# Will this change to a Trainium2 kernel pass its check?

The kernel runs 3 model parts in a row (lintf, moonenc, read2) on the 8 cores of one Trainium2 chip. It is written with Tile and Bass and kept as a source tree under src/, which a build step joins into one file. The check builds it, runs it in the instruction-level simulator with the race detector on, and compares the outputs with a reference. The source before the change passes.

## The change

~~~diff
--- a/src/moonenc/loads.py
+++ b/src/moonenc/loads.py
@@ -19,6 +19,6 @@
             out[f"m.w{n}{l}"] = M.w[n][:], ins["w_" + n][l].rearrange(by_dim, b=4)
         out[f"m.up{l}"] = M.up[: C.KP], ins["w_up"][l].rearrange(by_dim, b=4)
         out[f"m.b_up{l}"] = M.up[C.KP : C.KP + 1, 3, :], ins["b_up"][l : l + 1, :]
-        out[f"m.dn{l}"] = M.dn[:], ins["w_down"][l].rearrange(by_dim, b=C.HB)
+        out[f"m.dn{l}"] = M.dn[l][:], ins["w_down"][l].rearrange(by_dim, b=C.HB)
     return out
 
--- a/src/moonenc/mlp.py
+++ b/src/moonenc/mlp.py
@@ -59,7 +59,7 @@
     m = 0
     for g, count in enumerate(C.UP):
         pe.wait_ge(T.acC, l * C.AC_C + 3 + g)
-        last = mm.chain(pe, acc, [(M.hid[:, m + n, :], M.dn[:, m + n, :]) for n in range(count)], start=False, stop=g == 2)
+        last = mm.chain(pe, acc, [(M.hid[:, m + n, :], M.dn[l][:, m + n, :]) for n in range(count)], start=False, stop=g == 2)
         m += count
     last.then_inc(T.peC, 1)
     dve.wait_ge(T.peC, l * C.PE_C + 8)
--- a/src/moonenc/plan.py
+++ b/src/moonenc/plan.py
@@ -6,7 +6,7 @@
         z = Zone(nc, "turnw", "m")
         self.w = {n: z.put("w" + n, [KP, KB, D], BF) for n in "qkvo"}
         self.up = z.put("up", [KP + 1, KB, HID], BF)
-        self.dn = z.put("dn", [P, HB, D], BF)
+        self.dn = [z.put("dn0", [P, HB, D], BF), Zone(nc, "wo", "m").put("dn1", [P, HB, D], BF)]
         self.qkvA, self.mixA = [], []
         for l, (zone, at) in enumerate((("wo", 12288), ("hid", 0))):
             z = Zone(nc, zone, "m")
--- a/src/order.py
+++ b/src/order.py
@@ -4,10 +4,10 @@
     "l.x0", "l.x1", "l.x2", "l.x3", "l.x4", "l.x5", "l.wq", "l.wk", "l.wv", "l.b_v",
     "l.b_o", "l.wo0", "l.wo1", "l.g_m", "l.b_m", "l.b_mup", "l.wu", "l.wd", "l.b_mdown",
     "m.g_a0", "m.g_m0", "m.g_a1", "m.g_m1", "m.b_dn", "m.wq0", "m.wk0", "m.wv0", "m.wo0",
-    ("lm", "land_mix", 16), "m.up0", "m.b_up0", ("lm", "land_h2", 16), "m.dn0", "r.tab0", "r.tab1",
-    ("lm", "land_p3", 16), "r.tab2", ("mm", "land_qkv0", 16), "r.tab3", "m.wq1", "m.wk1", "m.wv1",
-    ("mm", "land_mix0", 16), "r.tab4", ("mm", "peC", 2), "m.wo1", ("mm", "peC", 7), "m.up1", "m.b_up1", ("mm", "peC", 8), "m.dn1",
-    ("mm", "land_qkv1", 16), "r.tab5", "r.gate", "r.up", "r.wd", "r.g_m", "r.g_out",
+    ("lm", "land_mix", 16), "m.up0", "m.b_up0", ("lm", "land_h2", 16), "m.dn0", "r.tab0", ("lm", "land_p3", 16), "r.tab1",
+    ("mm", "land_qkv0", 16), "r.tab2", ("lm", "sent", 16 * 11), "m.dn1",
+    ("mm", "land_mix0", 16), "m.wq1", "m.wk1", "m.wv1", "r.tab3", ("mm", "peC", 2), "m.wo1", ("mm", "peC", 7), "m.up1", "m.b_up1",
+    ("mm", "land_qkv1", 16), "r.tab4", "r.tab5", "r.gate", "r.up", "r.wd", "r.g_m", "r.g_out",
 )
 N = {name: n for n, name in enumerate(EARLY + OWN + tuple(x for x in REST if isinstance(x, str)))}
 
~~~

## Review

The change moves m.dn1 into a new region of zone wo, reorders the load queue and adds a wait on the semaphore sent. Which files make up src/, so that placement and waits can be followed?

~~~text
$ wc -l src/*
    1 src/NAME
  206 src/build.py
   24 src/common/arena.py
    7 src/common/banks.py
   31 src/common/consts.py
    6 src/common/exchange.py
   13 src/common/gaps.py
   10 src/common/mm.py
    9 src/common/names.py
   13 src/common/norm.py
    5 src/common/softmax.py
   13 src/common/stream.py
    6 src/common/warm.py
   12 src/lintf/config.py
   39 src/lintf/late.py
   31 src/lintf/loads.py
   74 src/lintf/merge.py
   83 src/lintf/mix.py
   72 src/lintf/mlp.py
   72 src/lintf/norm1.py
   50 src/lintf/plan.py
   73 src/lintf/program.py
   63 src/lintf/project.py
   12 src/main.py
  102 src/moonenc/attend.py
   11 src/moonenc/config.py
   23 src/moonenc/loads.py
   66 src/moonenc/mlp.py
   34 src/moonenc/normed.py
   45 src/moonenc/plan.py
   52 src/moonenc/program.py
   44 src/moonenc/project.py
   12 src/order.py
   43 src/read2/combine.py
   15 src/read2/config.py
   38 src/read2/fill.py
   16 src/read2/loads.py
   97 src/read2/mlp.py
   58 src/read2/plan.py
   22 src/read2/program.py
  106 src/read2/readout.py
   76 src/schedule.py
 1785 total
~~~

The context of the diff in moonenc/plan.py gives qkvA0 at byte 12288 of wo. Hazards to decide: dn1 against the qkvA0 bytes, and dn1 against earlier tiles of wo. Which lintf tiles lie in wo and elsewhere?

~~~text
$ cat -n src/lintf/plan.py | sed -n '1,50p'
1	from src.common.arena import Zone
2	from src.common.names import BF, F32, P
3	class Plan:
4	    def __init__(self, nc):
5	        def zone(name):
6	            return Zone(nc, name, "l")
7	        self.x = zone("x").put("x", [P, 6, 1024], BF)
8	        self.xh = zone("hid").put("xh", [P, 3, 1024], BF)
9	        self.hT = zone("norm").put("hT", [P, 8, 768], BF)
10	        z = zone("qkv")
11	        self.wq, self.wk, self.wv = (z.put(n, [P, 8, P], BF) for n in ("wq", "wk", "wv"))
12	        self.wo = zone("wo").put("wo", [P, 8, 1024], BF)
13	        z = zone("mlp")
14	        self.wd = z.put("wd", [P, 4, 1024], BF)
15	        self.wu = z.put("wu", [P, 8, 512], BF)
16	        self.h2A = zone("x").put("h2A", [P, 3, 8, 2, 8, 16], BF)
17	        self.got = zone("norm").put("got", [P, 6, 1024], BF)
18	        self.hid = zone("hid").put("hid", [P, 4, 768], BF)
19	        self.part = zone("wo").put("part", [P, 6, 1024], BF)
20	        z = zone("keep")
21	        self.qT = z.put("qT", [P, 768], BF)
22	        self.kT = z.put("kT", [P, 768], BF)
23	        self.e = z.put("e", [P, 2, 384], F32)
24	        self.xh2 = z.put("xh2", [96, 1024], BF, at=3072)
25	        z.at = 6144
26	        self.ktok = z.put("ktok", [P, 5, P], BF)
27	        self.va = z.put("va", [P, 6, 2, 65], BF)
28	        self.A = z.put("A", [P, 2, 6, P], BF)
29	        self.state = z.put("state", [P, 5, 130], BF)
30	        self.mix = z.put("mix", [P, 6, P], BF)
31	        self.mixT = z.put("mixT", [P, 8, 6, 16], BF)
32	        self.mixA = z.put("mixA", [P, 8, 96], BF)
33	        self.xo = z.put("xo", [96, 1024], BF)
34	        self.h2 = z.put("h2", [P, 6, 8, 16], BF)
35	        z.at = 21696
36	        self.x2 = z.put("x2", [96, 1024], F32)
37	        self.y = z.put("y", [96, 1024], BF)
38	        self.st = z.put("st", [P, 2, 2, 6], F32)
39	        self.mv = z.put("mv", [P, 6, 2], F32)
40	        self.rstd = z.put("rstd", [P, 6], F32)
41	        self.nmr = z.put("nmr", [P, 3], F32)
42	        self.den = z.put("den", [P, 6, 2], F32)
43	NAMES = ("pe1", "ac1", "dv1", "po1", "pe2", "ac2", "dv2", "pe3", "ac3", "dv3", "po3", "up", "hid", "dn", "pd", "pa", "sm", "bp", "bd", "ba", "bs", "y", "ready", "sent")
44	LANDS = ("mix", "h0", "h1", "h2", "p0", "p1", "p2", "p3", "b0", "b1")
45	class Marks:
46	    def __init__(self, tc):
47	        for n in NAMES:
48	            setattr(self, n, tc.alloc_semaphore("l_" + n, fresh=n == "ready"))
49	        for n in LANDS:
50	            setattr(self, "land_" + n, tc.alloc_semaphore("l_land_" + n, fresh=True))
~~~

The tile dn1 has shape P by HB by D. What are the values of HB and D, so that the byte length of dn1 can be computed?

~~~text
$ cat -n src/moonenc/config.py | sed -n '1,11p'
1	D, HEADS, E, TILES, OWN, EPS = 416, 8, 52, 6, 96, 1e-5
2	KB, KP, HB = 4, 104, 13
3	HID = 1664
4	SCALE = 0.138675049
5	UP = (5, 5, 3)
6	ON_ACT = (1, 4)
7	GAIN = 38
8	ROW = 64
9	PE_A, AC_A, DV_A, PO_A = 5, 5, 12, 1
10	PE_B, AC_B, DV_B = 3, 1, 4
11	PE_C, AC_C, DV_C, PO_C = 8, 5, 9, 1
~~~

Another hazard is a read2 tile in wo that is written while dn1 is still read. Which zones do the read2 tiles take, and at which offsets?

~~~text
$ cat -n src/read2/plan.py | sed -n '1,58p'
1	from src.common.arena import ZONES, Zone
2	from src.common.names import BF, F32, P
3	from src.read2.config import D, GROUPS, HID, KB, KP, OWN, TILES
4	class Plan:
5	    READOUT = ("stA", "pkA", "finA", "h2T", "pr", "pT", "o", "pack", "raw", "nm", "al", "gs", "stat", "cf", "cs", "small", "wide", "mixer", "fin")
6	    def __init__(self, nc, y):
7	        z = Zone(nc, "read", "r")
8	        self.gu = z.put("gu", [KP, KB, 2 * HID], BF)
9	        self.wd = z.put("wd", [KP, 2, D], BF)
10	        self.gain = z.put("gain", [OWN, 2, D], BF)
11	        self.h1A = z.put("h1A", [P, D], BF)
12	        self.ptA = z.put("ptA", [P, D], BF)
13	        self.h2A = z.put("h2A", [P, D], BF)
14	        self.stA = z.put("stA", [OWN, 8, 2], F32)
15	        self.tab = Zone(nc, "table", "r").put("tab", [P, GROUPS * TILES, D], BF)
16	        span = sum(ZONES[n][1] for n in ("mlp", "qkv", "x", "norm"))
17	        self.tabT = Zone(nc, "mlp", "r", span=span).put("tabT", [P, GROUPS, 4, 1024], BF)
18	        z = Zone(nc, "wo", "r")
19	        self.tab4 = z.put("tab4", [P, GROUPS, 512], BF)
20	        self.pkA = z.put("pkA", [P, D], BF)
21	        self.finA = z.put("finA", [P, D], BF)
22	        self.y = y[:OWN]
23	        z = Zone(nc, "turnw", "r")
24	        self.h1 = z.put("h1", [OWN, D], BF)
25	        self.hT = z.put("hT", [KP, KB, P], BF)
26	        self.th = z.put("th", [P, HID], F32)
27	        self.hid = z.put("hid", [P, HID], BF)
28	        self.hidT = z.put("hidT", [KP, 2, P], BF)
29	        self.part = z.put("part", [P, D], BF)
30	        self.h2 = z.put("h2", [OWN, D], BF)
31	        self.h2T = z.put("h2T", [P, 5, P], BF)
32	        self.pr = z.put("pr", [P, 2, 1024], BF)
33	        self.pT = z.put("pT", [P, 2, TILES, P], BF)
34	        self.o = z.put("o", [P, 2, D // 2], F32)
35	        self.pack = z.put("pack", [P, D], BF)
36	        self.st = z.put("st", [OWN, 2, 6], F32)
37	        self.mv = z.put("mv", [OWN, 2], F32)
38	        self.ms = z.put("ms", [OWN, 1], F32)
39	        self.rstd = z.put("rstd", [OWN, 1], F32)
40	        self.raw = z.put("raw", [P, 8], F32)
41	        self.nm = z.put("nm", [P, 8], F32)
42	        self.al = z.put("al", [P, 8], F32)
43	        self.gs = z.put("gs", [P, 8], F32)
44	        self.stat = z.put("stat", [P, 2], F32)
45	        self.cf = z.put("cf", [OWN, 8], F32)
46	        self.cs = z.put("cs", [OWN, 8], F32)
47	        self.small = z.put("small", [OWN, 8], F32)
48	        self.wide = z.put("wide", [OWN, 8, OWN], BF)
49	        self.mixer = z.put("mixer", [P, OWN], BF)
50	        self.fin = z.put("fin", [OWN, D], BF)
51	NAMES = ("pe", "ac", "dv", "po", "fp", "fd", "fa", "sc", "mx", "ex", "tn", "ev", "va", "acc", "peC", "acC", "dvC", "sent")
52	LANDS = ("h1", "pt", "h2", "st", "pk", "fin", "y0", "y1")
53	class Marks:
54	    def __init__(self, tc):
55	        for n in NAMES:
56	            setattr(self, n, tc.alloc_semaphore("r_" + n))
57	        for n in LANDS:
58	            setattr(self, "land_" + n, tc.alloc_semaphore("r_land_" + n, fresh=True))
~~~

The change adds a wait for 16 times 11 on lm.sent in the SP queue, and a further hazard is a wait that cannot be met or that other increments reach. Where does src/ name sent?

~~~text
$ grep -rnE 'sent\b|exchange\.' src
src/schedule.py:39:    exchange.gather(K.pool, y0[:, :, :], K.l.y[:], K.rm.land_y0, K.rm.sent, "R p f -> S R p f")
src/schedule.py:40:    exchange.gather(K.pool, y1[:, :, :], K.m.y[:], K.rm.land_y1, K.rm.sent, "R p f -> S R p f")
src/schedule.py:73:        for mark, sends in ((K.lm.sent, 11), (K.mm.sent, 4), (K.rm.sent, 8)):
src/moonenc/project.py:44:    exchange.scatter(pool, M.qkvA[l][:], src, T.land_qkv[l], T.sent, "R (i r) S c -> S (R r) i c", r=16)
src/moonenc/plan.py:37:NAMES = ("peA", "acA", "dvA", "poA", "peB", "acB", "dvB", "sc", "mx", "ex", "tn", "evd", "eva", "va", "peC", "acC", "dvC", "poC", "vec", "sent")
src/moonenc/attend.py:78:    exchange.scatter(pool, M.mixA[l][:], M.mix[:], T.land_mix[l], T.sent, "R (S r) i e -> S (i r) R e", r=16)
src/moonenc/program.py:17:    K.pool.wait_ge(K.lm.sent, 16 * 9)
src/read2/readout.py:104:    exchange.scatter(pool, R.stA[:], R.stat[:], T.land_st, T.sent, "R (S r) c -> S r R c", r=C.OWN)
src/read2/readout.py:106:    exchange.scatter(pool, R.pkA[:], R.pack[:], T.land_pk, T.sent, "R (S r) c -> S (R r) c", r=C.OWN)
src/read2/mlp.py:32:    exchange.gather(pool, R.h1A[:], R.h1[:], T.land_h1, T.sent, "R r c -> S (R r) c")
src/read2/mlp.py:78:    exchange.scatter(pool, R.ptA[:], R.part[:], T.land_pt, T.sent, "R (S r) c -> S (R r) c", r=C.OWN)
src/read2/mlp.py:97:    exchange.gather(pool, R.h2A[:], R.h2[:], T.land_h2, T.sent, "R r c -> S (R r) c")
src/read2/plan.py:51:NAMES = ("pe", "ac", "dv", "po", "fp", "fd", "fa", "sc", "mx", "ex", "tn", "ev", "va", "acc", "peC", "acC", "dvC", "sent")
src/read2/combine.py:43:    exchange.gather(pool, R.finA[:], R.fin[:], T.land_fin, T.sent, "R r c -> S (R r) c")
src/lintf/mix.py:83:    exchange.scatter(pool, L.mixA[:], L.mixT[:].rearrange("p s i r -> p s (i r)"), M.land_mix, M.sent, "R p S f -> S p R f")
src/lintf/mlp.py:51:    exchange.scatter(pool, dst, src, getattr(M, f"land_p{p}"), M.sent, "R (S r) i c -> S (R r) i c", r=16)
src/lintf/merge.py:74:        exchange.gather(pool, dst, src, getattr(M, f"land_h{p}"), M.sent, "R p f -> S p R f")
src/lintf/plan.py:43:NAMES = ("pe1", "ac1", "dv1", "po1", "pe2", "ac2", "dv2", "pe3", "ac3", "dv3", "po3", "up", "hid", "dn", "pd", "pa", "sm", "bp", "bd", "ba", "bs", "y", "ready", "sent")
src/lintf/late.py:25:    exchange.scatter(pool, L.got[:, tiles, at], L.part[:, tiles, at], mark, M.sent, "R (S r) i c -> S (R r) i c", r=16)
src/lintf/program.py:13:    exchange.credit(K.pool, K.lm.ready, K.lm.sent)
~~~

Constants give dn1 as 13 * 416 * 2 = 10816 bytes, below qkvA0 at 12288. But read2/plan.py line 19 puts tab4 at byte 0 of wo. Who writes tab4, and after which waits?

~~~text
$ cat -n src/read2/fill.py | sed -n '1,38p'
1	from src.common import banks, gaps, mm
2	from src.common.names import AF, P
3	from src.common.stream import RING
4	from src.read2 import config as C
5	from src.order import N
6	def wait_all(K, engine, units):
7	    gaps.wait_all(engine, K.rm.fd, K.rm.fa, C.FILL, units)
8	def turns(K, units):
9	    pe, R = K.pe, K.r
10	    for u in units:
11	        g, b = (u // 4, u % 4) if u < 24 else (u - 24, 4)
12	        gaps.wait_bank(pe, K.rm.fd, K.rm.fa, C.FILL, u)
13	        load = N[f"r.tab{g}"]
14	        pe.wait_ge(K.ring[load % RING], 16 * (load // RING + 1))
15	        out = banks.half(K.pairs, C.FILL[u][0])
16	        if b < 4:
17	            pairs = [(out[:, t * P : (t + 1) * P], R.tab[:, g * C.TILES + t, b * P : (b + 1) * P]) for t in range(C.TILES)]
18	        else:
19	            pairs = [(out[64 * (t // 4) : 64 * (t // 4) + 64, (t % 4) * P : (t % 4 + 1) * P], R.tab[:, g * C.TILES + t, 512:]) for t in range(C.TILES)]
20	        mm.turn(pe, K.c.ident, pairs).then_inc(K.rm.fp, 1)
21	def out(K, units, engine):
22	    R = K.r
23	    for u in units:
24	        if C.FILL[u][1] != engine:
25	            continue
26	        g, b = (u // 4, u % 4) if u < 24 else (u - 24, 4)
27	        src = banks.half(K.pairs, C.FILL[u][0])
28	        dst, src = (R.tabT[:, C.SLOT[g], b, :], src) if b < 4 else (R.tab4[:, g, :], src[:, :512])
29	        if engine == "dve":
30	            K.dve.wait_ge(K.rm.fp, u + 1)
31	            K.dve.tensor_copy(dst, src).then_inc(K.rm.fd, 1)
32	        else:
33	            K.act.wait_ge(K.rm.fp, u + 1)
34	            K.act.activation(dst, src, AF.Copy).then_inc(K.rm.fa, 1)
35	def window(K, units):
36	    turns(K, units)
37	    out(K, units, "act")
38	    out(K, units, "dve")
~~~

The readers of dn1 and the programs that call them decide how long dn1 lives. In which order does moonenc run its phases, and where are the fill steps placed?

~~~text
$ cat -n src/moonenc/program.py | sed -n '1,52p'
1	from src.common import banks, warm
2	from src.lintf import config as LC
3	from src.lintf import late
4	from src.moonenc import attend, mlp, normed, project
5	from src.moonenc import config as C
6	from src.read2 import fill
7	from src.read2.config import WINDOWS
8	def prepare(K):
9	    K.pool.memset(K.m.hM[96:, 3, :], 1.0).then_inc(K.mm.vec, 1)
10	    for n, t in enumerate((K.m.qT, K.m.kT)):
11	        K.pool.wait_ge(K.mm.vec, 4 + n)
12	        K.pool.memset(t[:], 0.0).then_inc(K.mm.vec, 1)
13	def run(K):
14	    M, T = K.m, K.mm
15	    def spin(bank, count):
16	        warm.spin(K.pe, K.c.ident, banks.bank(K.pairs, bank), count)
17	    K.pool.wait_ge(K.lm.sent, 16 * 9)
18	    K.pool.sem_inc(T.vec, 1)
19	    for e in (K.pe, K.act, K.dve):
20	        e.wait_ge(T.vec, 7)
21	    fill.wait_all(K, K.pe, WINDOWS[0].stop)
22	    for l in range(2):
23	        K.dve.wait_ge(K.lm.y if l == 0 else T.dvC, 1 if l == 0 else C.DV_C)
24	        normed.rows(K, M.x0 if l == 0 else M.x[:], T.dvA, T.poA, l * C.PO_A, l * C.DV_A)
25	        if l == 0:
26	            late.window(K, LC.LATE_WINDOWS[0])
27	        else:
28	            fill.window(K, WINDOWS[3])
29	            spin(4, 5)
30	        normed.turned(K, M.hT, C.GAIN + 8 * l, 0, T.peA, T.acA, T.dvA, l * C.PE_A, l * C.AC_A, l * C.DV_A)
31	        spin(4, 2)
32	        project.sums(K, l)
33	        project.turn_by_position(K, l)
34	        if l == 0:
35	            late.window(K, LC.LATE_WINDOWS[1])
36	            late.send(K, 0)
37	            late.send(K, 1)
38	            late.wait_all(K, K.pe, 12)
39	        else:
40	            fill.window(K, WINDOWS[4])
41	            K.pe.wait_ge(T.dvA, C.DV_A + 10)
42	            late.total(K, 1)
43	            fill.wait_all(K, K.pe, WINDOWS[4].stop)
44	            K.pe.wait_ge(K.lm.y, 3)
45	        attend.run(K, l)
46	        fill.window(K, WINDOWS[1 if l == 0 else 5])
47	        spin(1, 6)
48	        second = WINDOWS[2 if l == 0 else 6]
49	        mlp.merge(K, l, lambda: (fill.window(K, second), spin(6, 4)))
50	        fill.wait_all(K, K.pe, second.stop)
51	        mlp.hidden(K, l)
52	        mlp.second(K, l)
~~~

The new wait is on lm.sent at 16 * 11, and the grep showed the late exchange of part in this file. On which engine and after which waits are those last sends issued?

~~~text
$ cat -n src/lintf/late.py | sed -n '1,39p'
1	from src.common import banks, exchange, gaps, mm
2	from src.common.names import AF, OP, P
3	from src.lintf import config as C
4	def columns(n):
5	    return slice(C.NEXT + C.LATE_N * n, C.NEXT + C.LATE_N * (n + 1))
6	def window(K, units):
7	    pe, act, dve, L, M = K.pe, K.act, K.dve, K.l, K.lm
8	    for u in units:
9	        i, at = u // 2, columns(u % 2)
10	        gaps.wait_bank(pe, M.bd, M.ba, C.LATE, u)
11	        acc = banks.bank(K.pairs, C.LATE[u][0])[:, : C.LATE_N]
12	        mm.chain(pe, acc, [(L.hid[:, m, i * P : (i + 1) * P], L.wd[:, m, at]) for m in range(4)]).then_inc(M.bp, 1)
13	        if C.LATE[u][1] == "dve":
14	            dve.wait_ge(M.bp, u + 1)
15	            dve.tensor_copy(L.part[:, i, at], acc).then_inc(M.bd, 1)
16	        else:
17	            act.wait_ge(M.bp, u + 1)
18	            act.activation(L.part[:, i, at], acc, AF.Copy).then_inc(M.ba, 1)
19	def send(K, half):
20	    pool, L, M = K.pool, K.l, K.lm
21	    pool.wait_ge(K.mm.land_qkv0, 16)
22	    gaps.wait_all(pool, M.bd, M.ba, C.LATE, 6 * half + 6)
23	    tiles, at = slice(3 * half, 3 * half + 3), slice(C.NEXT, C.D)
24	    mark = M.land_b1 if half else M.land_b0
25	    exchange.scatter(pool, L.got[:, tiles, at], L.part[:, tiles, at], mark, M.sent, "R (S r) i c -> S (R r) i c", r=16)
26	def total(K, pair):
27	    pe, dve, L, M, c = K.pe, K.dve, K.l, K.lm, K.c
28	    pe.wait_ge(M.land_b0, 16)
29	    pe.wait_ge(M.land_b1, 16)
30	    row = slice(C.ROW_D, C.ROW_D + 1)
31	    for n in range(2):
32	        at = columns(n)
33	        pairs = [(c.ones[row, :96], c.rows[row, at])] + [(c.pick[:, 80 - 16 * i : 176 - 16 * i], L.got[:, i, at]) for i in range(6)]
34	        acc = banks.bank(K.pairs, 2 * pair + n)[:96, : C.LATE_N]
35	        mm.chain(pe, acc, pairs).then_inc(M.bs, 1)
36	        dve.wait_ge(M.bs, n + 1)
37	        dve.tensor_tensor(L.y[:, at], acc, L.x2[:, at], OP.add).then_inc(M.y, 1)
38	def wait_all(K, engine, units):
39	    gaps.wait_all(engine, K.lm.bd, K.lm.ba, C.LATE, units)
~~~

Units of 24 and above write tab4 at group u - 24 (fill.py lines 26 to 28), after only the fp wait. Which windows hold these units, and how many groups are there?

~~~text
$ cat -n src/read2/config.py | sed -n '1,15p'
1	D, WIDE, EXTRA, HID, OWN, EPS = 576, 416, 160, 192, 16, 1e-6
2	KB, KP = 6, 96
3	GROUPS, TILES = 6, 8
4	HALF = 288
5	SLOT = (1, 2, 3, 0, 4, 5)
6	_WINDOWS = (
7	    ((5, "act"), (6, "dve"), (5, "act"), (6, "dve")),
8	    ((4, "act"), (5, "dve")), ((5, "act"), (7, "act")),
9	    ((5, "act"), (7, "act")), ((5, "act"), (7, "dve"), (6, "dve"), (5, "act"), (7, "dve"), (6, "dve")),
10	    ((7, "dve"), (4, "act"), (5, "dve")), ((5, "act"), (7, "act")),
11	    ((7, "dve"), (6, "act"), (7, "dve")), ((6, "act"), (7, "dve"), (6, "act"), (7, "dve")), ((6, "act"), (7, "dve")),
12	)
13	FILL = sum(_WINDOWS, ())
14	_ENDS = [sum(map(len, _WINDOWS[: n + 1])) for n in range(len(_WINDOWS))]
15	WINDOWS = [range(end - len(w), end) for w, end in zip(_WINDOWS, _ENDS)]
~~~

The config ends the windows at 4, 6, 8, 10, 16, 19, 21, 24, 28, 30, so tab4 is written from windows 8 and 9. What stands before them on PE in the read2 program, and how do they relate to the last reads of dn1?

~~~text
$ cat -n src/read2/program.py | sed -n '1,22p'
1	from src.common import banks, warm
2	from src.read2 import combine, fill, mlp, readout
3	from src.read2.config import WINDOWS
4	def enter(K):
5	    def spin(bank, count):
6	        warm.spin(K.pe, K.c.ident, banks.bank(K.pairs, bank), count)
7	    K.dve.wait_ge(K.mm.dvC, 18)
8	    mlp.enter(K)
9	    fill.window(K, WINDOWS[7])
10	    spin(5, 8)
11	    mlp.hidden(K)
12	    mlp.partial(K)
13	    fill.window(K, WINDOWS[8])
14	    mlp.residual(K)
15	    spin(3, 2)
16	    mlp.total(K)
17	    fill.window(K, WINDOWS[9])
18	    spin(3, 8)
19	def leave(K):
20	    readout.run(K)
21	    combine.mixer(K)
22	    combine.result(K)
~~~

The sends of lm.sent seen so far are one credit, one in mix.py, one call in merge.py, mlp.send and two late sends. How many gathers does merge make, and how is the last read of l.wo ordered?

~~~text
$ cat -n src/lintf/merge.py | sed -n '1,74p'
1	from src.common import banks, exchange, mm, norm
2	from src.common.names import AF, OP
3	from src.common.stream import RING
4	from src.lintf import config as C
5	from src.order import N
6	def vectors(K):
7	    pool, c, M = K.pool, K.c, K.lm
8	    for n in ("g_m", "b_m", "b_mup"):
9	        pool.wait_ge(K.ring[N["l." + n] % RING], 16 * (N["l." + n] // RING + 1))
10	    pool.tensor_copy(c.cols[:, C.G_M : C.B_UP + 4], c.raw[:, C.G_M : C.B_UP + 4]).then_inc(M.po3, 1)
11	def residual(K):
12	    pe, L, c = K.pe, K.l, K.c
13	    pe.wait_ge(K.lm.ac2, 7)
14	    for n in ("xo", "b_o"):
15	        pe.wait_ge(K.ring[N["l." + n] % RING], 16 * (N["l." + n] // RING + 1))
16	    for n in range(2):
17	        at = slice(512 * n, 512 * n + 512)
18	        pairs = [(c.ident[:96, :96], L.xo[:, at]), (c.ones[0:1, :96], c.rows[C.ROW_O : C.ROW_O + 1, at])]
19	        mm.chain(pe, banks.bank(K.pairs, n)[:96, :], pairs, stop=False)
20	def sums(K):
21	    pe, L, M = K.pe, K.l, K.lm
22	    pe.wait_ge(M.land_mix, 16)
23	    for n in ("wo0", "wo1"):
24	        pe.wait_ge(K.ring[N["l." + n] % RING], 16 * (N["l." + n] // RING + 1))
25	    for n in range(2):
26	        at = slice(512 * n, 512 * n + 512)
27	        mm.chain(pe, banks.bank(K.pairs, n)[:96, :], [(L.mixA[:, r, :], L.wo[:, r, at]) for r in range(8)], start=False).then_inc(M.pe3, 1)
28	def normed(K):
29	    dve, act, pool, L, M = K.dve, K.act, K.pool, K.l, K.lm
30	    half = [banks.bank(K.pairs, n)[:96, :] for n in range(2)]
31	    st, mv, rstd, nmr = L.st[:96, 0], L.mv[:96, 0], L.rstd[:96, 0:1], L.nmr[:96, 0:1]
32	    for n in range(2):
33	        dve.wait_ge(M.pe3, 1 + n)
34	        last = norm.moments(dve, st[:, n : n + 1], half[n], 512)
35	    last.then_inc(M.dv3, 1)
36	    dve.wait_ge(M.dv3, 1)
37	    dve.bn_aggr(mv, st).then_inc(M.dv3, 1)
38	    dve.wait_ge(M.dv3, 2)
39	    dve.tensor_scalar(mv[:, 1:2], mv[:, 1:2], C.EPS, None, OP.add).then_inc(M.dv3, 1)
40	    pool.wait_ge(M.dv3, 3)
41	    norm.inverse(pool, rstd, mv[:, 1:2], K.c.half[:96]).then_inc(M.po3, 1)
42	    dve.wait_ge(M.po3, 2)
43	    norm.minus(dve, nmr, mv[:, 0:1], rstd).then_inc(M.dv3, 1)
44	    norm.center(dve, L.xh2[:, :512], half[0], mv[:, 0:1], rstd).then_inc(M.dv3, 1)
45	    act.wait_ge(M.dv3, 4)
46	    norm.center_act(act, L.xh2[:, 512:], half[1], nmr, rstd).then_inc(M.ac3, 1)
47	def turned(K):
48	    pe, act, dve, L, M, c = K.pe, K.act, K.dve, K.l, K.lm, K.c.cols
49	    pe.wait_ge(M.dv3, 5)
50	    pe.wait_ge(M.ac3, 1)
51	    x = L.xh2[:].rearrange("p (c j) -> p j c", j=8)
52	    for n, blocks in enumerate((range(5), range(5, 8))):
53	        out = banks.half(K.pairs, 2 + n)
54	        mm.turn(pe, K.c.ident, [(out[:, (j % 5) * 96 : (j % 5 + 1) * 96], x[:, j, :]) for j in blocks]).then_inc(M.pe3, 1)
55	    dve.wait_ge(M.pe3, 3)
56	    act.wait_ge(M.pe3, 4)
57	    for j in range(8):
58	        src = banks.half(K.pairs, 2 + j // 5)[:, (j % 5) * 96 : (j % 5 + 1) * 96].rearrange("p (i r) -> p i r", r=16)
59	        gain, bias = c[:, C.G_M + j : C.G_M + j + 1], c[:, C.B_M + j : C.B_M + j + 1]
60	        if j < 5:
61	            dve.tensor_scalar(L.h2[:, :, j, :], src, gain, bias, OP.mult, OP.add).then_inc(M.dv3, 1)
62	        else:
63	            act.activation(L.h2[:, :, j, :], src, AF.Identity, scale=gain, bias=bias).then_inc(M.ac3, 1)
64	    act.wait_ge(M.dv3, 5)
65	    for n in range(2):
66	        act.activation(L.x2[:, 512 * n : 512 * n + 512], banks.bank(K.pairs, n)[:96, :], AF.Copy).then_inc(M.ac3, 1)
67	def spread(K):
68	    pool, L, M = K.pool, K.l, K.lm
69	    pool.wait_ge(M.dv3, 10)
70	    pool.wait_ge(M.ac3, 4)
71	    for p, (i, n) in enumerate(C.PIECES):
72	        dst = L.h2A[:, p].rearrange("p s i j r -> p s (i j r)")
73	        src = L.h2[:, i : i + n].rearrange("p i j r -> p (i j r)")
74	        exchange.gather(pool, dst, src, getattr(M, f"land_h{p}"), M.sent, "R p f -> S p R f")
~~~

The gathers in merge run over C.PIECES, and the late sends wait for LATE units, which comes from the lintf config. How many PIECES, late units and windows, and how many SENDS, are there?

~~~text
$ cat -n src/lintf/config.py | sed -n '1,12p'
1	D, TILES, KB, EPS = 1024, 6, 8, 1e-5
2	HALF = 384
3	OWN = 96
4	PIECES = ((0, 2), (2, 2), (4, 2))
5	SENDS = ((0, 2), (2, 2), (4, 1), (5, 1))
6	NEXT, LATE_N = 416, 304
7	LATE = ((5, "act"), (7, "act"), (6, "act"), (5, "act"), (7, "dve"), (6, "act"), (5, "dve"), (7, "act"), (6, "dve"), (5, "act"), (7, "dve"), (5, "act"))
8	LATE_WINDOWS = (range(0, 4), range(4, 12))
9	G_A, B_A, B_QK, G_M, B_M, B_UP = 0, 8, 16, 18, 26, 34
10	EARLY = 18
11	NEG_B, B_ONE = 54, 56
12	ROW_O, ROW_D = 0, 32
~~~

The file readout.py stayed unread. One question is left for the check: does any hazard around dn1, the reordered queue or the lm.sent wait fire?

## Verdict

1. The change gives dn1 bytes 0 to 10816 of wo (13 * 416 * 2), issues it after lm.sent 176 and moves several loads. Before, dn1 shared dn0's memory and waited for peC 8.
2. Space: qkvA0 starts at 12288, so there is no overlap.
3. Overlap with part, which late.py writes on DVE and ACT and Pool sends after wait_all. Sends on lm.sent are credit 1, mix 1, merge 3 (PIECES), mlp 4 (SENDS) and late 2, together 11. At 16 each, 176 needs every send complete, so the reads of part are over. Reads of l.wo come earlier on PE than the late products. Closed.
4. tab4 lies at byte 0. Its units 24 to 29 are in windows 8 and 9, after second(1) on PE, and the copies wait for fp. Closed.
5. Queue cycle: the late sends need land_qkv0 and the late windows, which precede layer 0's attend. wo0, up0, dn0, tab0 and tab1 are ahead of the wait. tab2 serves windows 3 and 4, tab3 window 4, tab4 and tab5 windows 5 to 7, after land_qkv1. wq1 now waits for land_mix0, which layer 0's attend sends after its projections. Closed.
6. up1 and wo1 keep peC 7 and 2.
7. Weighing most: remote writes to pkA and finA in wo. They likely follow the h1 and h2 exchanges, which follow mm.dvC 18; readout.py was not read, so this stays open but light. The kernel likely passes.

Forecast: passes.

## The check

~~~text
tile_stack_lintf_moonenc_read2.py: 40 modules, 1620 lines
Relative error of output 0 in the simulator: 3.094e-03
Relative error of output 1 in the simulator: 3.569e-03
Relative error of output 2 in the simulator: 8.937e-03
1 passed
~~~

## What the pass rests on

The changed kernel passed, with errors of 3.094e-03, 3.569e-03 and 8.937e-03. The hazard of readout.py stayed open in the reading, but no failure showed. Does the kernel fail when the queue issues dn1 without the wait for the eleven lintf sends?

The wait for 16 * 11 on lm.sent keeps the load of dn1 into bytes 0 to 10816 of wo behind the two late sends, which read L.part in the same bytes, and so behind the DVE and ACT copies that fill it. Without it, SP issues the load after land_qkv0 and the ring wait of its slot. Pool starts the late sends after the same land_qkv0, so nothing orders the load with their reads. A data race should be reported.

~~~diff
--- a/src/order.py
+++ b/src/order.py
@@ -5,7 +5,7 @@
     "l.b_o", "l.wo0", "l.wo1", "l.g_m", "l.b_m", "l.b_mup", "l.wu", "l.wd", "l.b_mdown",
     "m.g_a0", "m.g_m0", "m.g_a1", "m.g_m1", "m.b_dn", "m.wq0", "m.wk0", "m.wv0", "m.wo0",
     ("lm", "land_mix", 16), "m.up0", "m.b_up0", ("lm", "land_h2", 16), "m.dn0", "r.tab0", ("lm", "land_p3", 16), "r.tab1",
-    ("mm", "land_qkv0", 16), "r.tab2", ("lm", "sent", 16 * 11), "m.dn1",
+    ("mm", "land_qkv0", 16), "r.tab2", "m.dn1",
     ("mm", "land_mix0", 16), "m.wq1", "m.wk1", "m.wv1", "r.tab3", ("mm", "peC", 2), "m.wo1", ("mm", "peC", 7), "m.up1", "m.b_up1",
     ("mm", "land_qkv1", 16), "r.tab4", "r.tab5", "r.gate", "r.up", "r.wd", "r.g_m", "r.g_out",
 )
~~~

The build should succeed and the run should stop with a RaceCondition from the race detector, between the DMA write of m_dn1 on the SP queue and an access to l_part, most likely the read of a late send.

~~~text
tile_stack_lintf_moonenc_read2.py: 40 modules, 1620 lines
E   concourse.bass_interp.WorkerRaceCondition: Worker process crashed during simulation: 1 (exit code 1), 2 (exit code 1), 3 (exit code 1), 4 (exit code 1), 5 (exit code 1), 6 (exit code 1), 7 (exit code 1), 8 (exit code 1)
E   Worker 1 raised bass_rust.RaceCondition: Single-core race (core 0)
E   WRITE(timed_kernel/m_dn1_144) without proper synchronization with prior op READ(timed_kernel/l_part_117) that updates l_sent to 160, but this WRITE only waited on l_sent >= 144. The prior op reads the source of core 0's remote-DMA group 10: 1 of 8 directions arrived; core 0 semaphore 154: arrival value 2, this WRITE is ordered after 0 (semaphore values counted in increments since the start of the program). The current op is SDMA packets on HWDGE queue of SP (qSPDynamicHW) engines 0,1,2,3,4,5,6,7,8,9,10,11,12,13,14,15 (#34 on engine 0).
E   Prior Instruction I-1295 :  PL RemoteDMABroadcastHostgenTriggerAnt wait:S[l_ba]>=5 out=[dt.bfloat16@timed_kernel/l_got_115_set+416:[[6144, 128], [1024, 3], [1, 608]]] in=[dt.bfloat16@timed_kernel/l_part_117_set+416:[[6144, 128], [1024, 3], [1, 608]]] contiguous_bytes=1216 remote_sem=154 remote_sem_name=l_land_b0 local_sem_update=SyncUpdate(sync_type='semaphore', id=145, ant_name='l_sent', update_mode='sem-add-imm', update_value=16, update_reg=None) src_stride_d=4194304 src_stride_i=262144 src_stride_j=2048 dst_stride_s=4194304 dst_stride_i=262144 dst_stride_j=2048 dim_i=16 dim_j=3 dst_shared=False cce=0 cce_dtype=0 replica_group_size=8 port_peer_only=False  layer=timed_kernel
E   Current Instruction I-282 :  SP DMACopy wait:S[load9]>=32 out=[dt.bfloat16@timed_kernel/m_dn1_144_set:[[5408, 128], [1, 5408]]] in=[dt.bfloat16@moonenc_w_down_set+692224:[[5408, 128], [1, 5408]]] queue=qSPDynamicHW mode=Copy oob_is_err=True cce_op=AluOpType.bypass single_packet=False ant_dge_precooked=True  update:S[load9]+=16 layer=timed_kernel
E   Prior READ AP: PhysicalAccessPattern(ap=[[6144, 16], [1024, 3], [1, 608]], offset=416, dtype=dt.bfloat16, dynamic_ap_info=None, memref='timed_kernel/l_part_117', memsetref='timed_kernel/l_part_117_set', shape_register=None, bass_ap=None)
E   Current WRITE AP: PhysicalAccessPattern(ap=[[5408, 128], [1, 5408]], offset=0, dtype=dt.bfloat16, dynamic_ap_info=None, memref='timed_kernel/m_dn1_144', memsetref='timed_kernel/m_dn1_144_set', shape_register=None, bass_ap=None)
E   Shadow view of prior READ:921
E   Shadow view of current WRITE:1019
E   Prior Instruction Traceback:
E     File "test_sim_stack_lintf_moonenc_read2.py", line 1161, in test_tile_stack_lintf_moonenc_read2
E       _rtest()
E     File "test_sim_stack_lintf_moonenc_read2.py", line 867, in test_tile_stack_lintf_moonenc_read2
E       _ret = tile_stack_lintf_moonenc_read2_kernel(tc, ins, outs)
E     File "src/main.py:12, in tile_stack_lintf_moonenc_read2_kernel
E       schedule__run(tc, ins, outs)
E     File "src/schedule.py:61, in schedule__run
E       moonenc_program__run(K)
E     File "src/moonenc/program.py:36, in moonenc_program__run
E       lintf_late__send(K, 0)
E     File "src/lintf/late.py:25, in lintf_late__send
E       common_exchange__scatter(pool, L.got[:, tiles, at], L.part[:, tiles, at], mark, M.sent, "R (S r) i c -> S (R r) i c", r=16)
E     File "src/common/exchange.py:2, in common_exchange__scatter
E       return pool.remote_dma_broadcast_einops(dst, src, remote_sem=recv, local_sem=local, rearrange=pattern, sizes=sizes or None)
E     File "concourse/bass.py", line 830, in remote_dma_broadcast_einops
E   Current Instruction Traceback:
E     File "test_sim_stack_lintf_moonenc_read2.py", line 1161, in test_tile_stack_lintf_moonenc_read2
E       _rtest()
E     File "test_sim_stack_lintf_moonenc_read2.py", line 867, in test_tile_stack_lintf_moonenc_read2
E       _ret = tile_stack_lintf_moonenc_read2_kernel(tc, ins, outs)
E     File "src/main.py:12, in tile_stack_lintf_moonenc_read2_kernel
E       schedule__run(tc, ins, outs)
E     File "src/schedule.py:59, in schedule__run
E       schedule__weights(K)
E     File "src/schedule.py:36, in schedule__weights
E       common_stream__run(queue, K, names, order__N, loads)
E     File "src/common/stream.py:13, in common_stream__run
E       queue.dma_start(*loads[name]).then_inc(K.ring[n % common_stream__RING], 16)
E   caused by RuntimeError: in instruction I-282: OpDebugInfo(OpDebugInfoData { op_name: None, tensorizer_id: None, filename: Some("tile_stack_lintf_moonenc_read2.py"), lineno: Some(295), bass_funcname: Some("common_stream__run"), kernel_name: Some("test_tile_stack_lintf_moonenc_read2:timed_kernel"), 
E   (The other workers' errors are in this exception's `raised`, and on stderr.)
1 failed
~~~

## Why

In src/order.py the SP queue waits for lm.sent 16 * 11 before it loads m.dn1 into bytes of zone wo that also belong to l.part, the source of the two late sends in src/lintf/late.py. The changed kernel passed. With that wait alone removed, the run stopped with a RaceCondition: the write of m_dn1 against the first late send's read of l_part, which updates l_sent to 160, while the write had waited only for 144. The runs do not isolate the count 11 from 10, nor the placement beside qkvA0 and tab4. In the sources that passed, the load of dn1 stood behind a wait for the previous use of its bytes, peC 8 before the change and lm.sent 176 after it; with the latter removed the run failed.

Read before the verdict: src/lintf/plan.py:1-50, src/moonenc/config.py:1-11, src/read2/plan.py:1-58, src/read2/fill.py:1-38, src/moonenc/program.py:1-52, src/lintf/late.py:1-39, src/read2/config.py:1-15, src/read2/program.py:1-22, src/lintf/merge.py:1-74, src/lintf/config.py:1-12.
